# Will this change to a Trainium2 kernel pass its check?

The kernel runs 3 model parts in a row (nomic, lumina, bloom560) on the 8 cores of one Trainium2 chip. It is written with Tile and Bass and kept as a source tree under src/, which a build step joins into one file. The check builds it, runs it in the instruction-level simulator with the race detector on, and compares the outputs with a reference. The source before the change passes.

## The change

~~~diff
--- a/src/bloom/flow.py
+++ b/src/bloom/flow.py
@@ -6,7 +6,7 @@
     for _ in range(n):
         yield
 def layer(core, exchange, parts_came, next_came):
-    yield from pause(20)
+    yield from pause(12)
     yield from b_qkv.gather_x(core, parts_came, next_came[1])
     yield from b_qkv.project(core)
     b_att.bias(core)
@@ -15,7 +15,7 @@
     yield from pause(4)
     yield from b_att.mix(core)
     came = b_att.share(core, exchange)
-    yield from pause(14)
+    yield from pause(9)
     yield from b_out.project(core, came)
     yield from b_out.ffn(core)
     yield
--- a/src/lumina/flow.py
+++ b/src/lumina/flow.py
@@ -45,8 +45,8 @@
     b_att.prepare(core)
     core.stream.hold(came)
     core.l_units.load(3, core.now())
+    free = [*core.now(), y_came.left]
     b_att.loads(core)
-    b_cache.weights(core, [*core.now(), y_came.left])
     l_ffn.start(core)
     core.warm(core.banks.slot[7], 6)
     for m in (blocks, *marks):
@@ -55,6 +55,8 @@
     next_ready.wait(pe)
     l_ffn.hidden(core, core.l_units, range(EARLY))
     parts_came = l_ffn.early(core, exchange, core.dve.mark())
+    core.stream.hold(parts_came)
+    b_cache.weights(core, free)
     steps = bloom.layer(core, exchange, parts_came, next_came)
     between = lambda: next(steps, None)
     hid = l_ffn.hidden(core, core.l_units, range(6, FT), between)
@@ -63,4 +65,5 @@
         l_fin.piece(core, exchange, q, bank, came)
     for _ in steps:
         pass
+    core.stream.hold(core.counts["b_mix"].mark())
 
--- a/src/schedule.py
+++ b/src/schedule.py
@@ -41,7 +41,7 @@
         exchange.emit()
         finished(core, done)
     with tc.If(nc.partition_id() == 0):
-        nc.sync.dma_start(out=outs[0][:, :], in_=core.dram["n_y0"][:, :])
+        nc.sync.dma_start(out=outs[0][:, :], in_=core.dram["n_y0"][:, :], max_dma_last_dim=D)
         for q, (first, n) in enumerate(PIECES):
             nc.sync.dma_start(out=outs[1][:, first:first + n], in_=core.dram[f"l_y1{q}"][:, :])
         nc.sync.dma_start(out=outs[2][:, :], in_=core.t["b_out"][:, :])
~~~

## Review

The change moves b_cache.weights in src/lumina/flow.py behind l_ffn.early, adds two stream holds, shortens two pauses and sets max_dma_last_dim. This look asks which files src/ holds.

~~~text
$ wc -l src/*
     1 src/NAME
    98 src/bloom/attention.py
    42 src/bloom/cache.py
    13 src/bloom/config.py
    24 src/bloom/flow.py
    31 src/bloom/norm.py
    63 src/bloom/out.py
    48 src/bloom/plan.py
    35 src/bloom/qkv.py
   206 src/build.py
    25 src/common/arena.py
   161 src/common/attention.py
    23 src/common/banks.py
    51 src/common/consts.py
    43 src/common/core.py
    83 src/common/exchange.py
    41 src/common/glu.py
     8 src/common/heads.py
     7 src/common/layout.py
    12 src/common/mm.py
    24 src/common/norms.py
    37 src/common/params.py
    88 src/common/rope.py
    36 src/common/sems.py
     1 src/common/stages.py
    21 src/common/stream.py
    20 src/common/topology.py
    30 src/lumina/attention.py
    16 src/lumina/config.py
    84 src/lumina/ffn.py
    25 src/lumina/finish.py
    65 src/lumina/flow.py
    60 src/lumina/fold.py
    29 src/lumina/handover.py
    30 src/lumina/inputs.py
    27 src/lumina/mod.py
    85 src/lumina/out_proj.py
    76 src/lumina/plan.py
    23 src/lumina/prep.py
    27 src/lumina/qkv.py
     8 src/main.py
    33 src/nomic/attention.py
    16 src/nomic/config.py
    59 src/nomic/ffn.py
    25 src/nomic/finish.py
   108 src/nomic/flow.py
    43 src/nomic/inputs.py
    66 src/nomic/out_proj.py
    57 src/nomic/plan.py
    52 src/nomic/prep.py
    27 src/nomic/qkv.py
    47 src/schedule.py
  2360 total
~~~

The diff shows free built from core.now() and y_came.left. Candidate hazards: a late weight load overwritten or overwriting, a sync deadlock through parts_came or b_mix, and shared bytes. This look asks, in src/lumina/ffn.py, what early sends and what the hidden loop loads on the stream.

~~~text
$ cat -n src/lumina/ffn.py | sed -n '1,80p'
1	from concourse import bass
2	from src.common.glu import copy_out, tile, two_halves
3	from src.common.mm import accumulate
4	from src.common.sems import Ring, Slot
5	from src.lumina.config import BLOCK, EARLY, FT, KD, NEXT, PAIR
6	class Units:
7	    def __init__(self, core):
8	        t = core.t
9	        self.core, self.view, self.slot = core, {}, {}
10	        self.kept = Ring(Slot(t[f"l_kept{i}"]) for i in range(2))
11	        self.ring = Ring(Slot(t[f"l_unit{i}"]) for i in range(10))
12	        head = [("g", 2), ("u", 2), ("g", 0), ("u", 0), ("g", 1), ("d", 0), ("d", 1), ("u", 1)]
13	        self.order = head + [(n, j) for j in range(3, FT // 2) for n in "gu"] + [("d", j) for j in range(2, FT // 2)]
14	    def load(self, count, after=()):
15	        first = ((self.core.pid >> 1) & 3) * 2
16	        for name, j in self.order[:count]:
17	            slot = (self.kept if name == "d" and j < 2 else self.ring).next()
18	            at = ((first + j) & 7) * 256
19	            if name == "d":
20	                view = slot.view[:, :].rearrange("p (k c) -> p k c", k=2)
21	                src = self.core.ins["lumina_w_down"][bass.ds(at, 256), :].rearrange("(k p) c -> p k c", p=128)
22	            else:
23	                view = slot.view[:, :].rearrange("p (k c) -> p k c", k=KD)
24	                src = self.core.ins["lumina_w_gate" if name == "g" else "lumina_w_up"].rearrange("(k p) c -> p k c", p=128)[:, :, bass.ds(at, 256)]
25	            self.core.stream.load(f"l_{name}{j}", view, src, [*slot.owed, *after])
26	            self.view[name, j], self.slot[name, j] = view, slot
27	        del self.order[:count]
28	    def lhsT(self, name, m):
29	        if m % 2 == 0:
30	            self.core.stream.need(self.core.nc.tensor, f"l_{name}{m // 2}")
31	        return [self.view[name, m // 2][:, k, 128 * (m % 2):128 * (m % 2 + 1)] for k in range(KD)]
32	def start(core):
33	    t = core.t
34	    core.glu_banks = core.banks.ring(4, 5, 6, 7)
35	    core.l_silu = Ring(Slot(t["l_silu"][:, i, :]) for i in range(2))
36	    core.l_gated_y = Slot(t["l_gated_y"])
37	    core.l_down, core.side = core.banks.ring(0, 1), core.banks.ring(2, 3)
38	def hidden(core, units, tiles, between=lambda: None):
39	    t = core.t
40	    for m in tiles:
41	        early = m < EARLY
42	        width = PAIR + NEXT if early else PAIR
43	        dests = [(t["l_hidT"][:, m, :], lambda view: view[:, 0:PAIR])]
44	        if early:
45	            dests.append((t["l_hidb"][:, m, :], lambda view: view[:, PAIR:PAIR + NEXT]))
46	        mark = tile(core, units.lhsT("g", m), units.lhsT("u", m), [t["l_H"][:, k, 0:width] for k in range(KD)], width, core.l_silu, dests, between)
47	        if m % 2:
48	            for name in "gu":
49	                units.slot[name, m // 2].give(core.pe.mark())
50	            units.load(2)
51	    return mark
52	def early(core, exchange, ready):
53	    t, pe = core.t, core.nc.tensor
54	    ready.wait(pe)
55	    core.stream.need(pe, "l_d0", "l_d1")
56	    units = core.l_units.view
57	    mark = two_halves(core, core.side.next(), NEXT, [t["l_hidb"][:, m, :] for m in range(EARLY)],
58	                      lambda cols: [units["d", m // 2][:, m % 2, cols] for m in range(EARLY)], t["l_bpart"])
59	    return exchange.post("l_bparts", lambda r: [(to, t["l_bparts"][NEXT * r:NEXT * (r + 1), :], t["l_bpart"][:, :]) for to in range(8)], [mark])
60	PIECES = ((0, 512), (512, 512), (1024, 384), (1408, 128))
61	def _down(core, units, which, cols, ps, between):
62	    t = core.t
63	    for m in range(0, FT, 4):
64	        core.stream.need(core.nc.tensor, f"l_d{m // 2}", f"l_d{m // 2 + 1}")
65	        pairs = [(t["l_hidT"][:, i, which], units.view["d", i // 2][:, i % 2, cols]) for i in range(m, m + 4)]
66	        inst = accumulate(core, ps, pairs, start=m == 0, stop=m + 4 == FT and which == slice(BLOCK, PAIR))
67	        if m + 4 < FT:
68	            between()
69	    return core.pe.by(inst)
70	def down(core, exchange, units, q, ready, between):
71	    t, pe = core.t, core.nc.tensor
72	    first, n = PIECES[q]
73	    cols = slice(first, first + n)
74	    ready.wait(pe)
75	    bank = core.l_down.next()
76	    ps = bank.take(pe)[:, 0:n]
77	    mark = copy_out(core, True, t["l_part"][:, cols], ps, _down(core, units, slice(BLOCK, PAIR), cols, ps, between))
78	    bank.give(mark)
79	    came = exchange.post(f"l_rs{q}", lambda r: [(r ^ 1, t["l_rs"][:, cols], t["l_part"][:, cols])], [mark])
80	    between()
~~~

The diff shows b_att.loads, b_att.prepare and b_att.share. This look asks in src/bloom/attention.py what they load.

~~~text
$ cat -n src/bloom/attention.py | sed -n '1,80p'
1	import numpy as np
2	from concourse import mybir
3	from src.common.banks import half_words
4	from src.common.mm import accumulate, transposes
5	from src.bloom.config import B, PAST, SCALE
6	TOP, SUM, INV, NEW, SLOPE = range(5)
7	def prepare(core):
8	    t, v = core.t, core.nc.vector
9	    core.dve.by(v.memset(t["b_Q"][:, :, :], 0.0))
10	    core.dve.by(v.memset(t["b_qk"][:, :, :, :], 0.0))
11	    core.dve.by(v.memset(t["b_one"][:, :], 1.0))
12	    core.dve.by(v.memset(t["b_ones"][:, :], 1.0))
13	def loads(core):
14	    t = core.t
15	    key = 4 * np.arange(128)[None, :] + np.arange(4)[:, None]
16	    table = core.nc.inline_tensor((PAST - key).reshape(1, PAST).astype(np.float32))
17	    after = core.now()
18	    core.stream.load("b_alibi", t["b_alibi"][:, :], table[:, :].to_broadcast([128, PAST]), after)
19	    core.stream.load("b_slope", t["b_slope"][:, :], core.ins["bloom560_slope"].unsqueeze(0).to_broadcast([128, 2]), after)
20	def bias(core):
21	    t, v, heads = core.t, core.nc.vector, core.c["spread_f32"]
22	    core.stream.need(v, "b_alibi", "b_slope")
23	    slope = t["b_stat"][:, SLOPE:SLOPE + 1]
24	    core.dve.by(v.tensor_mul(slope, t["b_slope"][:, 0:1], heads[:, 0:1])).wait(v)
25	    core.dve.by(v.scalar_tensor_tensor(slope, t["b_slope"][:, 1:2], heads[:, 64:65], slope, core.alu.mult, core.alu.add)).wait(v)
26	    core.dve.by(v.tensor_scalar_mul(slope, slope, -1.0)).wait(v)
27	    core.dve.by(v.tensor_scalar_mul(t["b_alibi"][:, :], t["b_alibi"][:, :], slope))
28	def scores(core):
29	    t, v, pe = core.t, core.nc.vector, core.nc.tensor
30	    core.dve.mark().wait(v)
31	    q, k = t["b_qkv"][:, 0, :], t["b_qkv"][:, 1, :]
32	    flat = t["b_Q"][:, :, :].rearrange("p b c -> p (b c)")
33	    for h in range(2):
34	        rows = slice(64 * h, 64 * (h + 1))
35	        core.dve.by(v.tensor_copy(flat[rows, B * h:B * h + 33 * (B - 1) + 1:33], q[rows, :]))
36	        four = lambda view: view[rows, :].unsqueeze(1).to_broadcast([64, 4, B])
37	        ready = core.dve.by(v.tensor_mul(t["b_qk"][rows, :, h, :], four(q), four(k)))
38	    bank, small = core.side.next(), core.side.next()
39	    ps = bank.take(pe)
40	    ready.wait(pe)
41	    for m in core.kt_ready:
42	        m.wait(pe)
43	    for i in range(4):
44	        for c in range(4):
45	            accumulate(core, ps[32 * c:32 * (c + 1), :], [(t["b_Q"][:, 4 * c + i, :], t["b_KT"][:, 4 * c + i, :])], start=i == 0, stop=i == 3)
46	    new = small.take(pe)[:, 0:1]
47	    done = core.pe.by(accumulate(core, new, [(t["b_qk"][:, :, :, :].rearrange("p c h b -> p (c h b)"), t["b_one"][:, :])]))
48	    yield
49	    stat, sc = t["b_stat"], t["b_scores"]
50	    done.wait(v)
51	    core.dve.by(v.scalar_tensor_tensor(sc[:, 0:PAST], ps, SCALE, t["b_alibi"][:, :], core.alu.mult, core.alu.add))
52	    mark = core.dve.by(v.tensor_scalar_mul(sc[:, PAST:PAST + 1], new, SCALE))
53	    bank.give(mark)
54	    small.give(mark)
55	    mark.wait(v)
56	    top = core.dve.by(v.tensor_reduce(stat[:, TOP:TOP + 1], sc[:, 0:PAST + 1], mybir.AxisListType.X, mybir.AluOpType.max, negate=True))
57	    done = core.on_act(t["b_P"][:, 0:PAST + 1], sc[:, 0:PAST + 1], "Exp", (top,), bias=stat[:, TOP:TOP + 1], accum_out=stat[:, SUM:SUM + 1])
58	    done.wait(v)
59	    core.dve.by(v.reciprocal(stat[:, INV:INV + 1], stat[:, SUM:SUM + 1])).wait(v)
60	    core.dve.by(v.tensor_mul(stat[:, NEW:NEW + 1], t["b_P"][:, PAST:PAST + 1], stat[:, INV:INV + 1])).wait(v)
61	    for i, col in enumerate((INV, NEW)):
62	        core.dve.by(v.tensor_scalar_mul(t["b_diag"][:, i, :], core.c["pick_f32"], stat[:, col:col + 1]))
63	    core.p_ready = done
64	def mix(core):
65	    t, v, pe = core.t, core.nc.vector, core.nc.tensor
66	    bank = core.side.next()
67	    ps = half_words(bank.take(pe))[:, 0:512].rearrange("p (j r) -> p j r", r=128)
68	    core.p_ready.wait(pe)
69	    done = core.pe.by(transposes(core, [(ps[:, j, :], t["b_P"][:, 128 * j:128 * (j + 1)]) for j in range(4)]))
70	    yield
71	    done.wait(v)
72	    turned = core.dve.by(v.tensor_copy(t["b_PT"][:, :, :], ps))
73	    bank.give(turned)
74	    bank = core.side.next()
75	    ps = bank.take(pe)
76	    core.stream.need(pe, "b_V")
77	    turned.wait(pe)
78	    spread = ps[:, 64:64 + 2 * B]
79	    accumulate(core, spread, [(core.c["spread_f32"], t["b_diag"][:, :, :].rearrange("p i b -> p (i b)"))])
80	    for part in range(4):
~~~

This look asks at which offsets src/bloom/plan.py places the bloom tiles and with what lifetimes.

~~~text
$ cat -n src/bloom/plan.py | sed -n '1,48p'
1	from src.common.arena import Region
2	from src.common.core import BF16, F32
3	from src.common.layout import F1, F2, KEYS, P, P_WORK, S, WO
4	from src.common.stages import B_ATT, B_FFN, END, L_FFN, L_OUT, L_QKV, N_FIN, N_PREP
5	from src.bloom.config import B, D, FT, KD, PAST
6	def place(core):
7	    Region(core, KEYS, F1, (L_QKV, B_ATT)).take("b_KT", [128, B, PAST], BF16)
8	    Region(core, P, P + 16384, (L_OUT, B_ATT)).take("b_V", [128, B, 2, 256], BF16)
9	    Region(core, WO, F2, (N_FIN, N_FIN)).take("b_K", [128, B, 2, 256], BF16)
10	    Region(core, P_WORK, P_WORK + 6144, (L_FFN, END)).take("b_wqkv", [128, KD, 384], BF16)
11	    a = Region(core, P_WORK + 9216, S, (L_FFN, END))
12	    a.take("b_wu", [128, KD, 128 * FT], BF16)
13	    a.take("b_scores", [128, PAST + 4], F32)
14	    a.take("b_alibi", [128, PAST], F32)
15	    a.take("b_P", [128, PAST + 4], BF16)
16	    Region(core, F1, WO, (L_FFN, END)).take("b_wd", [128, FT, D], BF16)
17	    c = Region(core, F2 + 6144 + 3072 + 6528, P, (L_FFN, END))
18	    Region(core, KEYS, F1, (B_FFN, END)).take("b_wo", [128, KD, D], BF16)
19	    c.take("b_parts", [128, D], BF16)
20	    s = core.t["spare"]
21	    s.life = (L_FFN, END)
22	    r = core.t["small"]
23	    r.life = (N_PREP, END)
24	    r.take("b_mixes", [128, KD, B], BF16)
25	    s.take("b_xT", [128, KD, B], BF16)
26	    s.take("b_x", [128, KD, B], F32)
27	    s.take("b_c", [128, KD, B], F32)
28	    s.take("b_sq", [128, KD, B], F32)
29	    s.take("b_h", [128, KD, B], BF16)
30	    s.take("b_mom", [128, 3, B], F32)
31	    s.take("b_qkv", [128, 3, B], F32)
32	    s.take("b_Q", [128, B, 32], BF16)
33	    s.take("b_qk", [128, 4, 2, B], F32)
34	    s.take("b_one", [128, 1], F32)
35	    s.take("b_slope", [128, 2], BF16)
36	    s.take("b_stat", [128, 8], F32)
37	    s.take("b_diag", [128, 2, B], F32)
38	    s.take("b_PT", [128, 4, 128], BF16)
39	    s.take("b_mix", [128, B], BF16)
40	    s.take("b_mid", [128, 2, B], F32)
41	    s.take("b_y", [128, KD, B], F32)
42	    s.take("b_pre", [128, FT, B], F32)
43	    s.take("b_hid", [128, FT, B], BF16)
44	    s.take("b_bias", [1, D], BF16)
45	    s.take("b_ones", [1, B], BF16)
46	    e = Region(core, F2 + 6144, F2 + 15744, (B_FFN, END))
47	    e.take("b_part", [B, D], BF16)
48	    e.take("b_out", [B, D], BF16)
~~~

The bloom tiles have to be set against the lumina tiles that are live at the moved load. This look asks where src/lumina/plan.py places its tiles and until which stage each lives.

~~~text
$ cat -n src/lumina/plan.py | sed -n '1,76p'
1	from src.common.arena import Region
2	from src.common.core import BF16, F32
3	from src.common.layout import END, F1, F2, FFN_STATE, KEYS, P, P_FOLDED, P_MOD, P_TABLES, P_WORK, S, W, WO
4	from src.common.norms import Moments
5	from src.common.stages import L_ATT, L_FFN, L_FIN, L_OUT, L_QKV, N_ATT, N_FFN, N_FIN, N_OUT, N_PREP, N_QKV
6	from src.lumina.config import BLOCK, D, EARLY, FT, HEADS, KD, KX, MODS, NEXT, PAIR, T
7	def place(core, low):
8	    w = Region(core, W, W + 9 * 6144, (L_QKV, L_FFN))
9	    for i in range(9):
10	        w.take(f"l_kept{i}" if i < 2 else f"l_unit{i - 2}", [128, 3072], BF16)
11	    w = Region(core, FFN_STATE + 18432, F2, (L_FFN, L_FFN))
12	    for i in range(7, 10):
13	        w.take(f"l_unit{i}", [128, 3072], BF16)
14	    Region(core, WO, F2, (L_QKV, L_OUT)).take("l_wo", [128, KD, D], BF16)
15	    Region(core, P, P_FOLDED, (N_PREP, N_FFN)).take("l_wraw", [128, KD, 3 * 64 * HEADS], BF16)
16	    Region(core, P_FOLDED, P_MOD, (N_FFN, L_QKV)).take("l_wf", [128, KX, 3 * 64 * HEADS], BF16)
17	    Region(core, P_MOD, P_TABLES, (N_PREP, N_OUT)).take("l_wmod", [128, KD, MODS * 128], BF16)
18	    low.take("l_cs", [128, 2, T // 128, 32], BF16)
19	    e = Region(core, P_TABLES, S, (N_PREP, N_ATT))
20	    e.take("l_nat", [128, T // 128, 256], BF16)
21	    Region(core, P_TABLES, S, (N_FFN, L_OUT)).take("l_m2", [128, D], BF16)
22	    e.life = (N_QKV, L_QKV)
23	    e.take("l_tabT", [128, 2, T], BF16)
24	    low.take("l_m5", [128, D], BF16)
25	    Region(core, P_WORK, S, (N_FFN, N_FFN)).take("l_fold", [128, 2, 3 * 64 * HEADS], F32)
26	    Region(core, P_WORK, S, (N_FIN, N_FIN)).take("l_xn", [128, D // 2], BF16)
27	    Region(core, P_MOD, P_WORK, (N_FIN, L_QKV)).take("l_xnT", [128, 8, KX, BLOCK], BF16)
28	    core.t["l_rope_at"] = Region(core, P_WORK, P_TABLES, (L_QKV, L_QKV))
29	    core.t["l_att_at"] = Region(core, P_WORK, P_WORK + 10400, (L_ATT, L_ATT))
30	    o = Region(core, P_WORK, P_WORK + 10400, (L_OUT, L_OUT))
31	    o.take("l_xn2", [128, D], BF16)
32	    o.take("l_gated", [128, 2, D // 4], F32)
33	    Region(core, o.at, S, (L_FIN, L_FIN)).take("l_gated_y", [128, 512], F32)
34	    o.take("l_h2T_own", [128, KD, BLOCK], BF16, (L_OUT, L_FFN))
35	    e = Region(core, P + 16384, P_WORK, (L_OUT, L_FIN))
36	    e.take("l_h2b", [128, KD, NEXT], BF16)
37	    e.take("l_x2b", [128, 8, NEXT], F32)
38	    e.take("l_bparts", [128, 1024], BF16)
39	    e.take("l_x2b_own", [128, 8, NEXT], F32)
40	    e.take("l_h2b_own", [128, KD, NEXT], BF16)
41	    e.life = (L_FFN, L_FIN)
42	    e.take("l_hidb", [128, EARLY, NEXT], BF16)
43	    e.take("l_bpart", [NEXT, 1024], BF16)
44	    e.take("l_silu", [128, 2, PAIR + NEXT], BF16)
45	    core.t["spare"] = e
46	    s = Region(core, S, END, (N_PREP, L_FIN))
47	    s.take("l_scond", [128, KD], BF16)
48	    s.take("l_modc", [128, MODS], F32)
49	    s.take("l_modT", [128, 8, MODS], F32)
50	    s.take("l_plus", [128, 2, KD], F32)
51	    s.take("l_modb", [128, 8 * MODS], BF16)
52	    s.take("l_bias", [128, 2, 3], F32)
53	    s.take("l_vbias", [1, 64 * HEADS], BF16)
54	    s.take("l_ones", [1, 128], BF16)
55	    core.t["l_mo"] = [Moments(s, f"l_mo{i}", 4) for i in range(2)]
56	    core.t["small"] = s
57	    a = Region(core, F2, P, (L_QKV, L_ATT))
58	    a.take("l_KT", [128, HEADS, T], BF16)
59	    a.take("l_QT", [128, HEADS, T], BF16)
60	    a.take("l_V", [128, T // 128, HEADS, 128], BF16)
61	    a.life = (L_ATT, L_OUT)
62	    a.take("l_mixA", [128, T], BF16)
63	    a.take("l_mixB", [64, T], BF16)
64	    Region(core, F1 + 3072, WO, (L_QKV, L_OUT)).take("l_mixT", [128, KD, BLOCK], BF16)
65	    Region(core, F1 + 6144, WO, (L_QKV, L_ATT)).take("l_QA", [128, T], BF16)
66	    Region(core, W + 9 * 6144, KEYS, (L_QKV, L_ATT)).take("l_KA", [128, T], BF16)
67	    b = Region(core, F2, P, (L_OUT, L_FIN))
68	    b.take("l_x2", [128, D], F32)
69	    b.life = (L_OUT, L_FFN)
70	    b.take("l_h2T", [128, KD, BLOCK], BF16)
71	    b.take("l_H", [128, KD, PAIR + NEXT], BF16)
72	    g = Region(core, FFN_STATE, FFN_STATE + 18432, (L_FFN, L_FIN))
73	    g.take("l_rs", [128, D], BF16)
74	    g.take("l_y", [128, D], BF16)
75	    g.take("l_hidT", [128, FT, PAIR], BF16)
76	    g.take("l_part", [128, D], BF16)
~~~

The diff shortens two pauses in src/bloom/flow.py. This look asks for the whole generator there and the order of its steps.

~~~text
$ cat -n src/bloom/flow.py | sed -n '1,24p'
1	from src.bloom import attention as b_att
2	from src.bloom import cache as b_cache
3	from src.bloom import out as b_out
4	from src.bloom import qkv as b_qkv
5	def pause(n):
6	    for _ in range(n):
7	        yield
8	def layer(core, exchange, parts_came, next_came):
9	    yield from pause(20)
10	    yield from b_qkv.gather_x(core, parts_came, next_came[1])
11	    yield from b_qkv.project(core)
12	    b_att.bias(core)
13	    yield from b_att.scores(core)
14	    b_cache.out_projection(core, [core.pe.mark()])
15	    yield from pause(4)
16	    yield from b_att.mix(core)
17	    came = b_att.share(core, exchange)
18	    yield from pause(14)
19	    yield from b_out.project(core, came)
20	    yield from b_out.ffn(core)
21	    yield
22	    came = b_out.parts(core, exchange)
23	    yield from pause(14)
24	    core.y2 = b_out.total(core, came)
~~~

The shortened pauses shift the later steps of the bloom layer. This look asks what src/bloom/out.py reads, takes and waits for in project and ffn.

~~~text
$ cat -n src/bloom/out.py | sed -n '1,63p'
1	from src.common.glu import two_halves
2	from src.common.mm import accumulate
3	from src.bloom.config import B, D, FT, KD
4	from src.bloom.norm import norm
5	def project(core, came):
6	    t, v, pe = core.t, core.nc.vector, core.nc.tensor
7	    bank = core.side.next()
8	    ps = bank.take(pe)[:, 0:KD * B].rearrange("p (m b) -> p m b", b=B)
9	    core.stream.need(pe, "b_wo")
10	    came.wait(pe)
11	    for m in range(KD):
12	        inst = accumulate(core, ps[:, m, :], [(t["b_wo"][:, k, 128 * m:128 * (m + 1)], t["b_mixes"][:, k, :]) for k in range(KD)])
13	        if m % 2 and m < KD - 1:
14	            yield
15	    done = core.pe.by(inst)
16	    yield
17	    done.wait(v)
18	    bias = core.params.col("b_b_o", 0, KD).unsqueeze(2).to_broadcast([128, KD, B])
19	    mark = core.dve.by(v.tensor_add(t["b_y"][:, :, :], ps, bias))
20	    bank.give(mark)
21	    mark.wait(v)
22	    core.dve.by(v.tensor_add(t["b_x"][:, :, :], t["b_x"][:, :, :], t["b_y"][:, :, :])).wait(v)
23	def ffn(core):
24	    t, v, pe = core.t, core.nc.vector, core.nc.tensor
25	    x = t["b_x"]
26	    yield from norm(core, x, "b_g_m", "b_b_m")
27	    bank = core.side.next()
28	    ps = bank.take(pe)[:, 0:FT * B].rearrange("p (m b) -> p m b", b=B)
29	    core.stream.need(pe, "b_wu")
30	    core.h_ready.wait(pe)
31	    for m in range(FT):
32	        accumulate(core, ps[:, m, :], [(t["b_wu"][:, k, 128 * m:128 * (m + 1)], t["b_h"][:, k, :]) for k in range(KD)])
33	    done = core.pe.by(core.last_matmul)
34	    yield
35	    done.wait(v)
36	    bias = core.params.col("b_b_up", 0, FT).unsqueeze(2).to_broadcast([128, FT, B])
37	    mark = core.dve.by(v.tensor_add(t["b_pre"][:, :, :], ps, bias))
38	    bank.give(mark)
39	    core.hid_ready = core.on_act(t["b_hid"][:, :, :], t["b_pre"][:, :, :], "Gelu_apprx_tanh", (mark,))
40	def parts(core, exchange):
41	    t, pe = core.t, core.nc.tensor
42	    core.stream.need(pe, "b_wd")
43	    core.hid_ready.wait(pe)
44	    mark = two_halves(core, core.side.next(), B, [t["b_hid"][:, m, :] for m in range(FT)],
45	                      lambda cols: [t["b_wd"][:, m, cols] for m in range(FT)], t["b_part"])
46	    return exchange.post("b_parts", lambda r: [(to, t["b_parts"][B * r:B * (r + 1), :], t["b_part"][:, :]) for to in range(8)], [mark])
47	def total(core, came):
48	    t, v, pe = core.t, core.nc.vector, core.nc.tensor
49	    core.stream.need(pe, "b_bias")
50	    came.wait(pe)
51	    marks = []
52	    for j in range(2):
53	        cols = slice(512 * j, 512 * (j + 1))
54	        bank = core.side.next()
55	        ps = bank.take(pe)[0:B, :]
56	        accumulate(core, ps, [(core.c["stack16"], t["b_parts"][:, cols])], stop=False)
57	        for i in range(4):
58	            k = 4 * j + i
59	            pe.matmul(ps[:, 128 * i:128 * (i + 1)], lhsT=t["b_x"][:, k, :], rhs=core.c["ident_f32"], start=False, stop=False, skip_group_check=True)
60	        core.pe.by(accumulate(core, ps, [(t["b_ones"][:, :], t["b_bias"][:, cols])], start=False)).wait(v)
61	        marks.append(core.dve.by(v.tensor_copy(t["b_out"][:, cols], ps)))
62	        bank.give(marks[-1])
63	    return marks
~~~

The first pause stands before b_qkv.gather_x and b_qkv.project. This look asks what src/bloom/qkv.py reads, which waits it makes and which banks it takes.

~~~text
$ cat -n src/bloom/qkv.py | sed -n '1,35p'
1	from src.common.mm import accumulate
2	from src.bloom.config import B, KD
3	from src.bloom.norm import norm
4	def gather_x(core, came, x2_came):
5	    t, pe, v = core.t, core.nc.tensor, core.nc.vector
6	    bank = core.side.next()
7	    ps = bank.take(pe)[:, 0:KD * B].rearrange("p (k b) -> p k b", b=B)
8	    came.wait(pe)
9	    for k in range(KD):
10	        inst = pe.matmul(ps[:, k, :], lhsT=t["l_bparts"][:, 128 * k:128 * (k + 1)], rhs=core.c["stack16"], start=True, stop=True)
11	    done = core.pe.by(inst)
12	    yield
13	    done.wait(v)
14	    x2_came.wait(v)
15	    gate = t["l_modT"][:, :, :].rearrange("p r m -> p (r m)")[:, 60:60 + KD].unsqueeze(2).to_broadcast([128, KD, B])
16	    mark = core.dve.by(v.tensor_mul(t["b_c"][:, :, :], ps, gate))
17	    bank.give(mark)
18	    mark.wait(v)
19	    core.dve.by(v.tensor_add(t["b_xT"][:, :, :], t["b_c"][:, :, :], t["l_x2b"][:, :, :])).wait(v)
20	def project(core):
21	    t, pe, v = core.t, core.nc.tensor, core.nc.vector
22	    core.dve.by(v.tensor_copy(t["b_x"][:, :, :], t["b_xT"][:, :, :])).wait(v)
23	    yield from norm(core, t["b_x"], "b_g_a", "b_b_a")
24	    bank = core.side.next()
25	    ps = bank.take(pe)[:, 0:3 * B].rearrange("p (n b) -> p n b", b=B)
26	    core.stream.need(pe, "b_wqkv")
27	    core.h_ready.wait(pe)
28	    for n in range(3):
29	        accumulate(core, ps[:, n, :], [(t["b_wqkv"][:, k, 128 * n:128 * (n + 1)], t["b_h"][:, k, :]) for k in range(KD)])
30	    done = core.pe.by(core.last_matmul)
31	    yield
32	    done.wait(v)
33	    for n, name in enumerate("qkv"):
34	        mark = core.dve.by(v.tensor_scalar_add(t["b_qkv"][:, n, :], ps[:, n, :], core.params.col(f"b_b_{name}")))
35	    bank.give(mark)
~~~

Lines of src/bloom/qkv.py showed waits on parts_came, next_came and b_wqkv, and core.side banks held across a yield. Hazards: b_out (B_FFN) may share bytes with l_H while the hidden loop still reads it; core.side banks reused before give; b_mix; max_dma_last_dim. How often does the glu tile call between?

~~~text
$ cat -n src/common/glu.py | sed -n '1,41p'
1	from src.common.mm import accumulate
2	def tile(core, gate, up, rhs, width, silu, dests, between=lambda: None):
3	    pe, v = core.nc.tensor, core.nc.vector
4	    banks, done = [core.glu_banks.next(), core.glu_banks.next()], []
5	    for bank, weights in zip(banks, (gate, up)):
6	        ps = bank.take(pe)[:, 0:width]
7	        shaped = ps if len(rhs[0].shape) == 2 else ps.rearrange("p (a b) -> p a b", b=rhs[0].shape[-1])
8	        pairs = list(zip(weights, rhs))
9	        half = len(pairs) // 2
10	        accumulate(core, shaped, pairs[:half], stop=False)
11	        between()
12	        done.append(core.pe.by(accumulate(core, shaped, pairs[half:], start=False)))
13	        between()
14	    s = silu.next()
15	    s.take(core.nc.scalar)
16	    act = core.on_act(s.view[:, 0:width], banks[0].view[:, 0:width], "Silu", (done[0],))
17	    banks[0].give(act)
18	    done[1].wait(v)
19	    act.wait(v)
20	    for out, pick in dests:
21	        mark = core.dve.by(v.tensor_mul(out, pick(s.view[:, 0:width]), pick(banks[1].view[:, 0:width])))
22	    banks[1].give(mark)
23	    s.give(mark)
24	    return mark
25	def two_halves(core, bank, rows, lhsT, weights, out):
26	    pe, v = core.nc.tensor, core.nc.vector
27	    ps = bank.take(pe)
28	    halves = [(ps[32 * j:32 * j + rows, :], weights(slice(512 * j, 512 * (j + 1)))) for j in range(2)]
29	    for k, a in enumerate(lhsT):
30	        for half, w in halves:
31	            accumulate(core, half, [(a, w[k])], start=k == 0, stop=k == len(lhsT) - 1)
32	    core.pe.by(core.last_matmul).wait(v)
33	    for j, (half, _) in enumerate(halves):
34	        mark = core.dve.by(v.tensor_copy(out[:, 512 * j:512 * (j + 1)], half))
35	    bank.give(mark)
36	    return mark
37	def copy_out(core, on_act, out, ps, done):
38	    if on_act:
39	        return core.on_act(out, ps, "Copy", (done,))
40	    done.wait(core.nc.vector)
41	    return core.dve.by(core.nc.vector.tensor_copy(out, ps))
~~~

src/common/glu.py lines 11 and 13 showed two between calls per weight side, four per tile, each after l_H reads. Where b_part is written relative to the hidden loop depends on the yields counted. This look asks how often norm in src/bloom/norm.py yields.

~~~text
$ cat -n src/bloom/norm.py | sed -n '1,31p'
1	from concourse import mybir
2	from src.common.mm import accumulate
3	from src.bloom.config import B, EPS, KD
4	def _average(core, src, out):
5	    pe, v = core.nc.tensor, core.nc.vector
6	    bank = core.side.next()
7	    ps = bank.take(pe)[:, 0:KD * B]
8	    core.dve.mark().wait(pe)
9	    done = core.pe.by(accumulate(core, ps, [(core.c["mean_f32"], src[:, :, :].rearrange("p k b -> p (k b)"))]))
10	    yield
11	    done.wait(v)
12	    mark = core.dve.by(v.tensor_reduce(out, ps.rearrange("p (k b) -> p b k", k=KD), mybir.AxisListType.X, mybir.AluOpType.add))
13	    bank.give(mark)
14	    mark.wait(v)
15	def norm(core, x, gain, bias):
16	    t, v = core.t, core.nc.vector
17	    c, sq, mom = t["b_c"], t["b_sq"], t["b_mom"]
18	    wide = lambda row: mom[:, row:row + 1, :].to_broadcast([128, KD, B])
19	    column = lambda name: core.params.col(name, 0, KD).unsqueeze(2).to_broadcast([128, KD, B])
20	    yield from _average(core, x, mom[:, 0, :])
21	    core.dve.by(v.tensor_sub(c[:, :, :], x[:, :, :], wide(0))).wait(v)
22	    core.dve.by(v.tensor_mul(sq[:, :, :], c[:, :, :], c[:, :, :])).wait(v)
23	    yield from _average(core, sq, mom[:, 1, :])
24	    ln = core.on_act(mom[:, 2, :], mom[:, 1, :], "Ln", (core.dve.mark(),), bias=core.c[f"eps{EPS}"])
25	    inv = core.on_act(mom[:, 2, :], mom[:, 2, :], "Exp", (ln,), scale=-0.5)
26	    core.dve.by(v.tensor_mul(c[:, :, :], c[:, :, :], column(gain))).wait(v)
27	    inv.wait(v)
28	    core.dve.by(v.tensor_mul(c[:, :, :], c[:, :, :], wide(2))).wait(v)
29	    core.h_ready = core.dve.by(v.tensor_add(t["b_h"][:, :, :], c[:, :, :], column(bias)))
30	    for _ in range(3):
31	        yield
~~~

norm yields five times: one in each _average call (lines 20 and 23) and three at lines 30 to 31. The rest of mix and share are still unread. This look asks how often mix still yields after line 80 and under which name share posts.

~~~text
$ cat -n src/bloom/attention.py | sed -n '78,98p'
78	    spread = ps[:, 64:64 + 2 * B]
79	    accumulate(core, spread, [(core.c["spread_f32"], t["b_diag"][:, :, :].rearrange("p i b -> p (i b)"))])
80	    for part in range(4):
81	        for b in range(4 * part, 4 * part + 4):
82	            for h in range(2):
83	                row = 32 * (b // 4) + B * h + b
84	                accumulate(core, ps[64 * h:64 * (h + 1), b:b + 1],
85	                           [(t["b_V"][:, b, h, 64 * j:64 * (j + 1)], t["b_PT"][:, j, row:row + 1]) for j in range(4)])
86	        done = core.pe.by(core.last_matmul)
87	        yield
88	    done.wait(v)
89	    mid = t["b_mid"]
90	    core.dve.by(v.tensor_copy(mid[:, :, :], spread.rearrange("p (i b) -> p i b", b=B))).wait(v)
91	    core.dve.by(v.tensor_mul(mid[:, 0, :], ps[:, 0:B], mid[:, 0, :]))
92	    mark = core.dve.by(v.tensor_mul(mid[:, 1, :], t["b_qkv"][:, 2, :], mid[:, 1, :]))
93	    bank.give(mark)
94	    mark.wait(v)
95	    core.mix_ready = core.dve.by(v.tensor_add(t["b_mix"][:, :], mid[:, 0, :], mid[:, 1, :]))
96	def share(core, exchange):
97	    t = core.t
98	    return exchange.post("b_mix", lambda r: [(to, t["b_mixes"][:, r, :], t["b_mix"][:, :]) for to in range(8)], [core.mix_ready])
~~~

mix yields four times after its first yield, and share posts under b_mix. This look asks for the constants FT, EARLY, D and T, and for every use of l_H, l_h2T, b_part, n_y0 and last_matmul in src/.

~~~text
$ grep -rnE '^[A-Z0-9_, ]*\b(FT|D|T|EARLY|KD)\b[A-Z0-9_, ]* = |"l_H"|"l_h2T"|"b_part"|n_y0|last_matmul|"b_out"|"b_KT"|"b_wo"' src
src/bloom/config.py:1:B, D, FF, E, PAST = 16, 1024, 4096, 64, 512
src/bloom/config.py:2:KD = D // 128
src/bloom/config.py:3:FT = FF // 8 // 128
src/bloom/plan.py:7:    Region(core, KEYS, F1, (L_QKV, B_ATT)).take("b_KT", [128, B, PAST], BF16)
src/bloom/plan.py:18:    Region(core, KEYS, F1, (B_FFN, END)).take("b_wo", [128, KD, D], BF16)
src/bloom/plan.py:47:    e.take("b_part", [B, D], BF16)
src/bloom/plan.py:48:    e.take("b_out", [B, D], BF16)
src/bloom/attention.py:45:            accumulate(core, ps[32 * c:32 * (c + 1), :], [(t["b_Q"][:, 4 * c + i, :], t["b_KT"][:, 4 * c + i, :])], start=i == 0, stop=i == 3)
src/bloom/attention.py:86:        done = core.pe.by(core.last_matmul)
src/bloom/cache.py:19:    out = t["b_KT"][:, 2 * two:2 * two + 2, :].rearrange("p b c -> p (b c)")
src/bloom/cache.py:38:        core.stream.load("b_wo", core.t["b_wo"][:, k:k + 4, :], view[:, k:k + 4, :], after)
src/bloom/qkv.py:30:    done = core.pe.by(core.last_matmul)
src/bloom/out.py:9:    core.stream.need(pe, "b_wo")
src/bloom/out.py:12:        inst = accumulate(core, ps[:, m, :], [(t["b_wo"][:, k, 128 * m:128 * (m + 1)], t["b_mixes"][:, k, :]) for k in range(KD)])
src/bloom/out.py:33:    done = core.pe.by(core.last_matmul)
src/bloom/out.py:45:                      lambda cols: [t["b_wd"][:, m, cols] for m in range(FT)], t["b_part"])
src/bloom/out.py:46:    return exchange.post("b_parts", lambda r: [(to, t["b_parts"][B * r:B * (r + 1), :], t["b_part"][:, :]) for to in range(8)], [mark])
src/bloom/out.py:61:        marks.append(core.dve.by(v.tensor_copy(t["b_out"][:, cols], ps)))
src/schedule.py:19:    stored = {"b_out": core.dve.mark(), **{name: core.counts[name].mark() for name in core.dram}}
src/schedule.py:23:    done[fin.sem, fin.n] = [t[:] for t in core.arena.tensors if t is not core.t["b_out"]] + [core.banks.all[:, :]]
src/schedule.py:27:    core.dram["n_y0"] = nc.dram_tensor("n_y0", [T, D], BF16)
src/schedule.py:44:        nc.sync.dma_start(out=outs[0][:, :], in_=core.dram["n_y0"][:, :])
src/schedule.py:47:        nc.sync.dma_start(out=outs[2][:, :], in_=core.t["b_out"][:, :])
src/common/mm.py:5:    core.last_matmul = inst
src/common/glu.py:32:    core.pe.by(core.last_matmul).wait(v)
src/nomic/config.py:1:T, D, FF, E = 1280, 768, 3072, 64
src/nomic/config.py:2:KD = D // 128
src/nomic/config.py:8:FT = FF // 2 // 128
src/nomic/finish.py:20:    t, y0 = core.t, core.dram["n_y0"]
src/nomic/finish.py:25:    return exchange.post("n_y0", moves, marks)
src/nomic/ffn.py:30:        out.append((ps, core.pe.by(core.last_matmul)))
src/nomic/ffn.py:58:        out.append(([ps[0:rows, :] for ps, _ in halves], core.pe.by(core.last_matmul)))
src/nomic/out_proj.py:17:            yield core.pe.by(core.last_matmul)
src/lumina/config.py:1:T, D, FF, E = 1024, 1536, 4096, 64
src/lumina/config.py:2:KD, KX = D // 128, D // 256
src/lumina/config.py:5:NEXT, EARLY = 16, 4
src/lumina/config.py:7:FT = FF // 2 // 128
src/lumina/plan.py:70:    b.take("l_h2T", [128, KD, BLOCK], BF16)
src/lumina/plan.py:71:    b.take("l_H", [128, KD, PAIR + NEXT], BF16)
src/lumina/fold.py:37:    core.pe.by(core.last_matmul).wait(v)
(45 lines in all)
~~~

With FT 16 for lumina, hidden gives 10 x 4 = 40 calls. Still open: the unit of max_dma_last_dim and y_came's source tile. Does the changed kernel pass?

## Verdict

1. The change issues the b_cache.weights loads later on sync, behind parts_came, shortens pauses by 8 and 5, adds a b_mix wait, limits one output DMA.
2. Weights: before and now they wait for marks taken at the same point, plus y_came.left; b_att.loads raises no pe, act or dve count. Readers use stream.need (qkv.py 26, out.py 29, 42, 49). The tile behind y_came was not read; likely harmless.
3. Deadlock: parts_came is posted from l_ffn.early, whose loads were issued earlier; b_mix is held last.
4. Heaviest risk: b_part and b_out lie on l_h2T and l_H (F2+6144 to F2+15744). hidden makes 10 x 4 = 40 between calls. gather_x comes at call 13, b_out.project at 39, b_out.parts at 50, so its DVE copy, behind a PE mark, follows the hidden matmuls.
5. total takes core.side banks 2 and 3; down uses 0 and 1. Norm, scores and mix give their banks before the ring returns to them.
6. b_wo over b_KT waits for the PE mark after scores.
7. Open: max_dma_last_dim's unit (D is 768); likely harmless. Passing weighs most.

Forecast: passes.

## The check

~~~text
tile_stack_nomic_lumina_bloom560.py: 50 modules, 2208 lines
Relative error of output 0 in the simulator: 4.426e-03
Relative error of output 1 in the simulator: 5.023e-03
Relative error of output 2 in the simulator: 6.404e-03
1 passed
~~~

## What the pass rests on

The forecast held: the check printed 1 passed; why was not shown. The tile behind y_came was left open. This look asks which tiles src/nomic/plan.py places in the bytes of b_wd (F1 to WO), b_wu or b_wqkv, with their stages.

~~~text
$ grep -rnE 'Region\(|take\(' src/nomic/plan.py
8:    w = Region(core, W, A, (N_PREP, N_FFN))
9:    w.take("n_wqkv", [128, KD, 3 * 64 * HEADS], BF16, (N_PREP, N_QKV))
10:    w.take("n_wo", [128, KD, D], BF16, (N_PREP, N_OUT))
11:    w.take("n_wg", [128, KD, FT * 128], BF16)
12:    s = Region(core, w.at, A, (N_QKV, N_ATT))
13:    s.take("n_KA", [128, T], BF16)
14:    s.take("n_QA", [128, OWN], BF16)
16:    u = Region(core, WO, F2, (N_ATT, N_FFN))
17:    u.take("n_wu", [128, KD, FT * 128], BF16)
18:    u.take("n_wd", [128, FT, D], BF16)
19:    a = Region(core, A, F1, (N_PREP, N_FIN))
20:    a.take("n_rows", [128, 4, D], BF16)
21:    a.take("n_x_main", [128, D], BF16, (N_PREP, N_OUT))
22:    a.take("n_x_rest", [REST, D], BF16, (N_PREP, N_OUT))
24:    a.take("n_mixT", [128, KD, BLOCK], BF16, (N_ATT, N_OUT))
25:    a.take("n_mixA", [128, OWN], BF16, (N_ATT, N_OUT))
26:    a.take("n_mixB", [64, OWN], BF16, (N_ATT, N_OUT))
27:    a.take("n_x1_main", [128, D], BF16, (N_OUT, N_FIN))
28:    a.take("n_x1_rest", [REST, D], BF16, (N_OUT, N_FIN))
29:    a.take("n_x1T", [128, 2, KD, BLOCK], BF16, (N_OUT, N_FFN))
30:    a.take("n_rs_main", [128, D], BF16, (N_FFN, N_FIN))
31:    a.take("n_rs_rest", [REST, D], BF16, (N_FFN, N_FIN))
32:    e = Region(core, F1, F2 + 1024, (N_PREP, N_QKV))
33:    e.take("n_xT", [128, 2, KD, OWN], BF16)
34:    e.take("n_tabT", [128, 2, T], BF16)
35:    core.t["n_rope_at"] = Region(core, e.at, e.at + 4608, (N_QKV, N_QKV))
36:    e.take("n_x_nat", [128, 10, D + 256], BF16, (N_PREP, N_PREP))
38:    e.take("n_cs", [128, 2, 10, 32], BF16, (N_PREP, N_PREP))
39:    k = Region(core, F2 + 1024, P, (N_PREP, N_ATT))
40:    k.take("n_KT", [128, HEADS, T], BF16)
41:    k.take("n_QT", [128, HEADS, OWN], BF16)
42:    k.take("n_V", [128, T // 128, HEADS, 128], BF16)
43:    core.t["n_sums_at"] = Region(core, k.at, P, (N_QKV, N_ATT))
44:    f = Region(core, F1, WO, (N_FIN, L_OUT))
45:    f.take("n_y_main", [128, D], BF16)
46:    f.take("n_y_rest", [REST, D], BF16)
48:    f.take("n_xhat_main", [128, D], BF16)
49:    f.take("n_xhat_rest", [REST, D], BF16)
50:    h = Region(core, F2, P, (N_FFN, N_FFN))
51:    h.take("n_silu", [128, 2, UNIT], BF16)
(46 lines in all)
~~~

The call to n_fin.gather posts y_came. This look asks in src/nomic/finish.py from which tile the post sends.

~~~text
$ cat -n src/nomic/finish.py | sed -n '1,25p'
1	from src.common.norms import rstd, stats
2	from src.nomic.config import D, EPS, MAIN, REST, block_of
3	HALF = D // 2
4	def normalize(core, n, rows, name, halves, done):
5	    t, v, mo = core.t, core.nc.vector, core.t["n_mo"][n]
6	    agg = stats(core, mo, rows, halves, [done])
7	    inv = rstd(core, mo, rows, EPS, [agg])
8	    agg.wait(v)
9	    mid, y = t[f"n_mid_{name}"], t[f"n_y_{name}"]
10	    for j in range(2):
11	        cols = slice(HALF * j, HALF * (j + 1))
12	        mark = core.dve.by(v.scalar_tensor_tensor(mid[0:rows, cols], halves[j], mo.mean(rows), t["n_rows"][0:rows, 2, cols],
13	                                                  core.alu.subtract, core.alu.mult))
14	        core.banks.slot[2 * n + j].give(mark)
15	    mark.wait(v)
16	    inv.wait(v)
17	    return core.dve.by(v.scalar_tensor_tensor(y[0:rows, :], mid[0:rows, :], mo.inv(rows), t["n_rows"][0:rows, 3, :],
18	                                              core.alu.mult, core.alu.add))
19	def gather(core, exchange, marks):
20	    t, y0 = core.t, core.dram["n_y0"]
21	    def moves(r):
22	        b = block_of(r)
23	        return [(0, y0[256 + MAIN * b:256 + MAIN * (b + 1), :], t["n_y_main"][:, :]),
24	                (0, y0[REST * b:REST * (b + 1), :], t["n_y_rest"][0:REST, :])]
25	    return exchange.post("n_y0", moves, marks)
~~~

plan.py lines 44 and 45 start n_y_main at F1 until L_OUT, where bloom/plan.py line 16 starts b_wd; finish.py line 23 sends it as n_y0. This look asks whether the end of src/common/exchange.py makes gpsimd wait for left counts.

~~~text
$ cat -n src/common/exchange.py | sed -n '76,83p'
76	    def emit(self):
77	        pool = self.core.nc.gpsimd
78	        counts = {id(p.left): p.left for p in self.items if isinstance(p, Post)}
79	        for arm in pool.switch_core_id(n=256):
80	            for item in self.items:
81	                item.emit(pool, arm)
82	            for left in counts.values():
83	                pool.wait_ge(left.sem, left.n)
~~~

Still open is whether the source of n_y0 is shown free by another wait. This look asks which lines of src/ wait on a left mark or name y_came.

~~~text
$ grep -rnE '\.left|_left|y_came|lefts' src
src/schedule.py:16:    for m in (core.pe.mark(), core.dve.mark(), core.pool.mark(), *(c.mark() for name, c in core.counts.items() if name.endswith("_left"))):
src/common/exchange.py:16:        self.count, self.left, self.after, self.near_only = count, left, after, near_only
src/common/exchange.py:25:        self.mark.left = Mark(left, left.n)
src/common/exchange.py:51:            pool.remote_dma_fused(batch, local_sem=self.left.sem)
src/common/exchange.py:53:            pool.sem_inc(self.left.sem, max(self.own))
src/common/exchange.py:69:        p = Post(self.core.count(name), self.core.count(name + "_left"), moves, list(after), near_only)
src/common/exchange.py:78:        counts = {id(p.left): p.left for p in self.items if isinstance(p, Post)}
src/nomic/flow.py:62:    came.left.wait(v)
src/nomic/flow.py:63:    n_in.ffn(core, [*core.now(), came.left])
src/nomic/flow.py:97:    lefts = [main_came.left, rest_came.left, *(m.left for m in arrived)]
src/nomic/flow.py:98:    core.l_padded = l_att.surround(core, exchange, [*core.now(), *lefts])
src/nomic/flow.py:99:    y_came = n_fin.gather(core, exchange, [y_main, y_rest, far])
src/nomic/flow.py:105:    core.l_units.load(7, [fed, *lefts])
src/nomic/flow.py:107:    core.l_units.load(2, [*core.kt_ready, *lefts])
src/nomic/flow.py:108:    return (own, *near), far, y_came
src/lumina/handover.py:28:    far = exchange.post("l_xnT_far", moves((4, 5, 6, 7)), [first.left])
src/lumina/flow.py:12:def layer(core, exchange, near, far, y_came):
src/lumina/flow.py:48:    free = [*core.now(), y_came.left]
src/lumina/out_proj.py:18:        m.left.wait(v)
~~~

The grep over src/ showed y_came.left in src/lumina/flow.py line 48 alone; exchange.py line 83 and schedule.py line 16 wait for left counts only at the ends, so the send of n_y_main has no other wait on its own left mark ahead of b_wd. Is the kernel reported as racing without it?

y_came.left in free shows that the n_y0 send has finished reading n_y_main. That tile starts at F1 (nomic/plan.py lines 44 and 45), where b_wd starts (bloom/plan.py line 16). The sync load of b_wd waits for it through free. Neither core.now() nor parts_came shows that this remote read has completed: gpsimd issues it earlier, but it ends asynchronously. Without the mark the b_wd load may overwrite bytes still being sent, a data race between the remote DMA's read and the load's write.

~~~diff
--- a/src/lumina/flow.py
+++ b/src/lumina/flow.py
@@ -45,7 +45,7 @@
     b_att.prepare(core)
     core.stream.hold(came)
     core.l_units.load(3, core.now())
-    free = [*core.now(), y_came.left]
+    free = core.now()
     b_att.loads(core)
     l_ffn.start(core)
     core.warm(core.banks.slot[7], 6)
~~~

Data race: the race detector likely reports RaceCondition between the n_y0 remote DMA reading n_y_main or n_y_rest and the sync DMA writing b_wd, in the bytes from F1 on.

~~~text
tile_stack_nomic_lumina_bloom560.py: 50 modules, 2208 lines
Relative error of output 0 in the simulator: 4.426e-03
Relative error of output 1 in the simulator: 5.023e-03
Relative error of output 2 in the simulator: 6.404e-03
1 passed
~~~

The run printed 1 passed, so that forecast failed: with y_came.left gone no race was reported; likely another order covers that send. This try turns to the other hazard: at one step per between call, b_out is written at call 64, after hidden's 40. Does a double pace break l_H?

The pace of one bloom step per between call keeps total behind the hidden loop. b_out's columns 512 to 1023 lie at F2+9216 to F2+10240, where l_H starts (F2+6144+3072; bloom/plan.py 46 to 48, lumina/plan.py 67 to 71). At two steps per call, total's step 64 falls at call 32, the end of tile 13 of hidden. Tiles 14 and 15 still read l_H, and no wait orders tile 14's matmuls with the DVE copies into b_out.

~~~diff
--- a/src/lumina/flow.py
+++ b/src/lumina/flow.py
@@ -58,7 +58,7 @@
     core.stream.hold(parts_came)
     b_cache.weights(core, free)
     steps = bloom.layer(core, exchange, parts_came, next_came)
-    between = lambda: next(steps, None)
+    between = lambda: (next(steps, None), next(steps, None))
     hid = l_ffn.hidden(core, core.l_units, range(6, FT), between)
     for q in range(len(PIECES)):
         bank, came = l_ffn.down(core, exchange, core.l_units, q, hid, between)
~~~

Data race: likely RaceCondition between the DVE copy into b_out (out.py line 61) and the PE's read of l_H in hidden (glu.py lines 10 and 12); a bad read of l_H is second.

~~~text
tile_stack_nomic_lumina_bloom560.py: 50 modules, 2208 lines
E   concourse.bass_interp.WorkerRaceCondition: Worker process crashed during simulation: 3 (exit code 1), 5 (exit code 1)
E   Worker 3 raised bass_rust.RaceCondition: Single-core race (core 2)
E   WRITE(timed_kernel/b_out_236) without proper synchronization with prior op READ(timed_kernel/l_H_197) which is PE instruction #2005, but this WRITE is only synchronized with PE instructions through #2004.
E   Prior Instruction I-4339 :  PE Matmult wait:S[act]>=265 out=[dt.float32@psum_all_set+2048:[[4096, 128], [1, 256]]] in=[dt.bfloat16@timed_kernel/l_H_197_set:[[3264, 128], [1, 256]], dt.bfloat16@timed_kernel/l_unit4_143_set:[[3072, 128], [1, 128]]] start_tensor_calc=True stop_tensor_calc=False tile_size=(128, 128) tile_position=(0, 0)  layer=timed_kernel
E   Current Instruction I-4331 : DVE TensorCopy wait:S[pe]>=463 out=[dt.bfloat16@timed_kernel/b_out_236_set+512:[[1024, 16], [1, 512]]] in=[dt.float32@psum_all_set+1536:[[4096, 16], [1, 512]]]  update:S[dve]++1 layer=timed_kernel
E   Prior READ AP: PhysicalAccessPattern(ap=[[3264, 128], [1, 256]], offset=0, dtype=dt.bfloat16, dynamic_ap_info=None, memref='timed_kernel/l_H_197', memsetref='timed_kernel/l_H_197_set', shape_register=None, bass_ap=None)
E   Current WRITE AP: PhysicalAccessPattern(ap=[[1024, 16], [1, 512]], offset=512, dtype=dt.bfloat16, dynamic_ap_info=None, memref='timed_kernel/b_out_236', memsetref='timed_kernel/b_out_236_set', shape_register=None, bass_ap=None)
E   Shadow view of prior READ:2170
E   Shadow view of current WRITE:2979
E   Prior Instruction Traceback:
E     File "test_sim_stack_nomic_lumina_bloom560.py", line 1161, in test_tile_stack_nomic_lumina_bloom560
E       _rtest()
E     File "test_sim_stack_nomic_lumina_bloom560.py", line 867, in test_tile_stack_nomic_lumina_bloom560
E       _ret = tile_stack_nomic_lumina_bloom560_kernel(tc, ins, outs)
E     File "src/main.py:8, in tile_stack_nomic_lumina_bloom560_kernel
E       schedule__run(tc, ins, outs)
E     File "src/schedule.py:40, in schedule__run
E       lumina_flow__layer(core, exchange, *nomic_flow__layer(core, exchange))
E     File "src/lumina/flow.py:62, in lumina_flow__layer
E       hid = lumina_ffn__hidden(core, core.l_units, range(6, lumina_config__FT), between)
E     File "src/lumina/ffn.py:46, in lumina_ffn__hidden
E       mark = common_glu__tile(core, units.lhsT("g", m), units.lhsT("u", m), [t["l_H"][:, k, 0:width] for k in range(lumina_config__KD)], width, core.l_silu, dests, between)
E     File "src/common/glu.py:10, in common_glu__tile
E       common_mm__accumulate(core, shaped, pairs[:half], stop=False)
E     File "src/common/mm.py:4, in common_mm__accumulate
E       inst = core.nc.tensor.matmul(out, lhsT=lhsT, rhs=rhs, start=start and i == 0, stop=stop and i == last, **kw)
E   Current Instruction Traceback:
E     File "test_sim_stack_nomic_lumina_bloom560.py", line 1161, in test_tile_stack_nomic_lumina_bloom560
E       _rtest()
E     File "test_sim_stack_nomic_lumina_bloom560.py", line 867, in test_tile_stack_nomic_lumina_bloom560
E       _ret = tile_stack_nomic_lumina_bloom560_kernel(tc, ins, outs)
E     File "src/main.py:8, in tile_stack_nomic_lumina_bloom560_kernel
E       schedule__run(tc, ins, outs)
E     File "src/schedule.py:40, in schedule__run
E       lumina_flow__layer(core, exchange, *nomic_flow__layer(core, exchange))
E     File "src/lumina/flow.py:62, in lumina_flow__layer
E       hid = lumina_ffn__hidden(core, core.l_units, range(6, lumina_config__FT), between)
E     File "src/lumina/ffn.py:46, in lumina_ffn__hidden
E       mark = common_glu__tile(core, units.lhsT("g", m), units.lhsT("u", m), [t["l_H"][:, k, 0:width] for k in range(lumina_config__KD)], width, core.l_silu, dests, between)
E     File "src/common/glu.py:13, in common_glu__tile
...
E     File "src/bloom/out.py:61, in bloom_out__total
E       marks.append(core.dve.by(v.tensor_copy(t["b_out"][:, cols], ps)))
E   caused by RuntimeError: in instruction I-4331: OpDebugInfo(OpDebugInfoData { op_name: None, tensorizer_id: None, filename: Some("tile_stack_nomic_lumina_bloom560.py"), lineno: Some(832), bass_funcname: Some("bloom_out__total"), kernel_name: Some("test_tile_stack_nomic_lumina_bloom560:timed_kernel"), 
E   (The other workers' errors are in this exception's `raised`, and on stderr.)
1 failed
~~~

## Why

The changed kernel passes with total (src/bloom/out.py) writing b_out after the hidden matmuls that read l_H. Columns 512 to 1023 of b_out start at F2+9216, where l_H starts. Hidden makes 40 between calls, and total comes at call 64. With two steps per between call, total fell inside hidden, and the run stopped with RaceCondition: the DVE write of b_out against the PE read of l_H. The runs do not isolate the moved weights, the holds or max_dma_last_dim.

The first try slipped in holding that core.now() and parts_came leave the n_y0 send unordered with the b_wd load: without y_came.left no race was reported, and the run does not show why.

In these runs, b_out over l_H held with total after hidden's last matmul and failed with total inside hidden.

Read before the verdict: src/lumina/ffn.py:1-80, src/bloom/attention.py:1-80, src/bloom/plan.py:1-48, src/lumina/plan.py:1-76, src/bloom/flow.py:1-24, src/bloom/out.py:1-63, src/bloom/qkv.py:1-35, src/common/glu.py:1-41, src/bloom/norm.py:1-31, src/bloom/attention.py:78-98.
